# Will this change to a Trainium2 kernel pass its check?

The kernel runs 3 model parts in a row (beit, dsv2, gptneo) on the 8 cores of one Trainium2 chip. It is written with Tile and Bass and kept as a source tree under src/, which a build step joins into one file. The check builds it, runs it in the instruction-level simulator with the race detector on, and compares the outputs with a reference. The source before the change passes.

## The change

~~~diff
--- a/src/beit/stages.py
+++ b/src/beit/stages.py
@@ -45,10 +45,9 @@
     nc, tc, arena, c, s, t = k.nc, k.tc, k.arena, k.c, k.s, k.b
     done = {}
     with tc.tile_critical(name="beit_in", done=done):
-        nc.sync.wait_ge(s.pe, 1)
         sp = k.load(done, "dsv2.wqr", "dsv2.wqr")
         sp = stream.own(nc, s, done, dsv2_loads.own_tiles(k.d, k.ins, k.on_sp), k.d.wkvo, sp)
-        k.load(done, "beit.wo", "dsv2.grow", sp)
+        k.load(done, "beit.wo", "dsv2.lift", sp)
         warm(nc, arena, c, 5, 12)
         at = norm_in.run(nc, arena, c, t, s)
         done.update({(s.dve, at[2] - 1): [c.cols_a[:]], (s.dve, at[2]): [c.cols_b[:]]})
@@ -68,7 +67,7 @@
         with tc.tile_critical(name="beit_out", done=done):
             stream.behind(nc, t.mixr[:])
             k.load(done, "beit.wup", "beit.wdn")
-            warm(nc, arena, c, 6, 11)
+            warm(nc, arena, c, 6, 13)
             at = out_proj.project(nc, arena, c, t, s)
             warm(nc, arena, c, 6, 12)
             at = out_proj.norm(nc, arena, c, t, s, at)
--- a/src/common/order.py
+++ b/src/common/order.py
@@ -1,9 +1,9 @@
 ORDER = (
     "beit.x0", "beit.x1", "beit.x2", "beit.x3", "beit.wq", "beit.wk", "beit.wv", "beit.hank0", "beit.hank1",
-    "dsv2.wqr", "beit.wo", "beit.bor", "beit.lsr", "dsv2.cos", "dsv2.sin", "dsv2.grow",
+    "dsv2.wqr", "beit.wo", "beit.bor", "beit.lsr", "dsv2.cos", "dsv2.sin", "dsv2.grow", "dsv2.lift",
     "beit.wup", "beit.wdn",
     "dsv2.wg0",
-    "dsv2.lift", "gptneo.k0", "gptneo.k1", "dsv2.wo", "dsv2.wu0",
+    "gptneo.k0", "gptneo.k1", "dsv2.wo", "dsv2.wu0",
     "dsv2.wu4", "dsv2.wg2", "dsv2.wu2", "dsv2.wg1", "dsv2.wu1", "dsv2.sg1", "dsv2.su1", "dsv2.wd0", "dsv2.wd1", "dsv2.wd2", "dsv2.wd3",
     "gptneo.wk", "gptneo.wv",
     "gptneo.wq", "gptneo.v0", "gptneo.v1", "gptneo.wo",
--- a/src/dsv2/finish.py
+++ b/src/dsv2/finish.py
@@ -18,7 +18,7 @@
         nc.vector.wait_ge(*mark)
     return mark
 def add_up_on_pe(nc, arena, c, t, h, n, bank):
-    part, own, rows = {2: (t.yall2, t.y1n2, t.x2n[:, 2, 0:128]), 3: (t.yall3, t.y1n3, t.x2n[:, 2, 128:256])}[n]
+    part, own, rows = {1: (t.yall1, t.y1n1, t.x2n[:, 1, :]), 2: (t.yall2, t.y1n2, t.x2n[:, 2, 0:128]), 3: (t.yall3, t.y1n3, t.x2n[:, 2, 128:256])}[n]
     y = arena.bank(bank, part.shape[2])
     nc.vector.wait_ge(*h.mark("pe", accumulate(nc, y, ((c.eye[:], part[:, r, :]) for r in range(8)))))
     return h.mark("dve", nc.vector.tensor_tensor(own[:], y, rows, ALU.add))
--- a/src/dsv2/stages.py
+++ b/src/dsv2/stages.py
@@ -17,7 +17,7 @@
         done = {}
         with tc.tile_critical(name="dsv2_entry", done=done):
             nc.sync.wait_ge(s.pe, 3)
-            k.load(done, "dsv2.lift", "dsv2.wu0")
+            k.load(done, "gptneo.k0", "dsv2.wu0")
             warm(nc, arena, c, 1, 3)
             at = latents.norm(nc, arena, c, t, s)
             query.piece(nc, arena, t, 0)
@@ -43,20 +43,20 @@
                                  c.eye, c.ones, c.mask, *arena.banks])
         for n, (dst, src) in enumerate(zip((t.mix0, t.mix1, t.mix2, t.mix3), mix.sent(t))):
             gather(cc, n, dst[:], src[:])
-        gptneo.keys(k, 0)
+        for h in range(2):
+            gptneo.keys(k, h)
 def experts(k):
     nc, tc, arena, c, s, t = k.nc, k.tc, k.arena, k.c, k.s, k.d
     with tc.collective(replica_groups=EVERY, shared_outs=[x[:] for x in (*hidden.landed(t), t.ssall)], sems=5) as cc:
         done = {}
         with tc.tile_critical(name="dsv2_out", done=done):
-            warm(nc, arena, c, 3, 4)
+            warm(nc, arena, c, 3, 3)
             at = out_proj.run(nc, arena, c, t, s)
             done.update({(s.dve, 6): [t.xgs0[:]], (s.dve, 7): [t.xgs1[:]], (s.dve, 9): [t.xgs2[:]], (s.dve, 10): [t.xgs3[:]], (s.dve, 11): [t.x2T[:]]})
             settle(done, s, at, [t.wo, t.mix0, t.mix1, t.mix2, t.mix3, *landing(k), t.mine, t.resid, t.residg, c.cols_b, c.ones, c.eye,
                                  *[arena.banks[i] for i in (0, 1, 3, 4, 5)]])
         for n, (dst, src) in enumerate(zip(hidden.landed(t), out_proj.sent(t))):
             gather(cc, n, dst[:], src[:])
-        gptneo.keys(k, 1)
         done = {}
         with tc.tile_critical(name="dsv2_ss", done=done):
             at = out_proj.squares(nc, arena, c, t, s)
--- a/src/gptneo/stages.py
+++ b/src/gptneo/stages.py
@@ -31,20 +31,21 @@
         nc.vector.wait_ge(*of_q)
         nc.vector.wait_ge(*of_rst)
         of_qb = qkv.query(nc, arena, t, h)
-        summed1 = add_up(nc, d, h, d.yall1, 1)
         tile.fill(14)
         of_k, of_v = (qkv.project(nc, arena, t, h, s, name) for name in ("wk", "wv"))
         nc.vector.wait_ge(*of_k)
         of_prod = qkv.key(nc, arena, t, h)
         nc.vector.wait_ge(*of_v)
         of_vn = qkv.value(nc, arena, t, h)
+        nc.tensor.wait_ge(*tile.free[0])
+        summed1 = add_up_on_pe(nc, arena, c, d, h, 1, 0)
         k.tile = tile
-        for q in range(3):
+        for q in (1, 2):
             finish(done, tile.free[q], arena.banks[q])
         finish(done, tile.free[1], tile.sent(0))
         finish(done, tile.free[2], tile.sent(1))
-        finish(done, summed, d.yall0, d.y1n0, t.xb)
-        finish(done, summed1, d.yall1, d.y1n1, d.four, d.x2n)
+        finish(done, summed, d.yall0, d.y1n0, d.four, t.xb)
+        finish(done, summed1, d.yall1, d.y1n1, d.x2n, arena.banks[0])
         finish(done, of_rst, arena.banks[6])
         finish(done, of_qb, t.qb, t.qf, arena.banks[4])
         finish(done, of_prod, t.kn, t.prod, arena.banks[5])
~~~

## Review

The change moves dsv2.lift earlier in the load order, drops a wait on s.pe in beit_in, moves gptneo.keys(k, 1), and shifts the yall1 sum to the tensor engine. Which semaphores and loads surround the dropped wait in src/beit/stages.py?

~~~text
$ cat -n src/beit/stages.py | sed -n '1,80p'
1	from src.beit import attention as mix
2	from src.beit import finish, loads, mlp, norm_in, out_proj, qkv
3	from src.common import consts, stream
4	from src.common.exchange import EVERY, gather, scatter
5	from src.common.sems import settle
6	from src.common.warm import warm
7	from src.dsv2 import loads as dsv2_loads
8	from src.dsv2 import start as dsv2
9	def flat(x):
10	    return x[:].rearrange("p r k c -> p r (k c)")
11	def start(k):
12	    nc, c, s, t, d = k.nc, k.c, k.s, k.b, k.d
13	    nc.scalar.preload_act_table_set("natural_log_exp_and_others")
14	    done = {}
15	    with k.tc.tile_critical(name="loads_in", done=done):
16	        consts.load_first(nc, c, s, k.ins)
17	        k.load(done, "beit.x0", "beit.hank1")
18	        consts.load_columns(nc, c, s, k.ins)
19	        k.on_sp = nc.sync.partition_id()
20	        nc.sync.nop().then_inc(s.sp, 1)
21	        nc.scalar.nop().then_inc(s.act, 1)
22	        done.update({(s.sp, 10): [c.rows_a[:], c.rows_b[:]], (s.act, 1): [c.first[:]]})
23	    with k.tc.tile_critical(name="pid_dve", done={(s.dve, 1): []}):
24	        k.on_dve = nc.vector.partition_id()
25	        nc.vector.nop().then_inc(s.dve, 1)
26	    consts.build(nc, c)
27	    done = {}
28	    with k.tc.tile_critical(name="own", done=done):
29	        out_proj.choose(nc, c, t, s, k.on_dve)
30	        dsv2.choose(k)
31	        done.update({(s.dve, 2): [t.sel[:], c.eye[:]], (s.dve, 4): [d.mine[:]]})
32	def vectors(k):
33	    arena, c, s, t, done = k.arena, k.c, k.s, k.b, {}
34	    with k.tc.tile_critical(name="beit_vec", done=done):
35	        at = out_proj.vectors(k.nc, arena, c, t, s)
36	        settle(done, s, at, [t.lsa, t.lsr, t.bls, c.cols_a, c.ones, arena.banks[3]])
37	def own_rows(k):
38	    nc, s, t, done = k.nc, k.s, k.b, {}
39	    with k.tc.tile_critical(name="beit_own", done=done):
40	        out_proj.own_rows(nc, k.arena, t).then_inc(s.pe, 1)
41	        k.pid = nc.gpsimd.partition_id()
42	        nc.gpsimd.nop().then_inc(s.pool, 1)
43	        done.update({(s.pe, 1): [t.sel[:], t.x[:], k.arena.banks[5][:]], (s.pool, 1): []})
44	def attention(k):
45	    nc, tc, arena, c, s, t = k.nc, k.tc, k.arena, k.c, k.s, k.b
46	    done = {}
47	    with tc.tile_critical(name="beit_in", done=done):
48	        nc.sync.wait_ge(s.pe, 1)
49	        sp = k.load(done, "dsv2.wqr", "dsv2.wqr")
50	        sp = stream.own(nc, s, done, dsv2_loads.own_tiles(k.d, k.ins, k.on_sp), k.d.wkvo, sp)
51	        k.load(done, "beit.wo", "dsv2.grow", sp)
52	        warm(nc, arena, c, 5, 12)
53	        at = norm_in.run(nc, arena, c, t, s)
54	        done.update({(s.dve, at[2] - 1): [c.cols_a[:]], (s.dve, at[2]): [c.cols_b[:]]})
55	        at = qkv.run(nc, arena, c, t, s, at)
56	        at = mix.run(nc, arena, c, t, s, at)
57	        settle(done, s, at, [t.x, t.h, t.hT, t.stats, t.aggr, t.small, t.wq, t.wk, t.wv, t.qT, t.kT, t.v, t.p, t.pt, t.mixT, t.hank,
58	                             t.gb, c.eye, c.flip, c.ones, c.first, c.rows_a, c.rows_b, c.eps6, *arena.banks])
59	def feed_forward(k):
60	    nc, tc, arena, c, s, t = k.nc, k.tc, k.arena, k.c, k.s, k.b
61	    land = [t.mixr, *mlp.landing(t), t.yall0, t.yall1, t.yall2, t.yall3, *dsv2.landing(k), k.d.rall, k.d.wkv]
62	    with tc.collective(replica_groups=EVERY, shared_outs=[x[:] for x in land], sems=15) as cc:
63	        scatter(cc, 0, t.mixr[:], t.mixT[:], "R p (S c) -> S p R c")
64	        own_rows(k)
65	        vectors(k)
66	        dsv2.fold_query(k)
67	        done = {}
68	        with tc.tile_critical(name="beit_out", done=done):
69	            stream.behind(nc, t.mixr[:])
70	            k.load(done, "beit.wup", "beit.wdn")
71	            warm(nc, arena, c, 6, 11)
72	            at = out_proj.project(nc, arena, c, t, s)
73	            warm(nc, arena, c, 6, 12)
74	            at = out_proj.norm(nc, arena, c, t, s, at)
75	            done.update({(s.act, at[1] - 1): [t.hs0[:]], (s.dve, at[2] - 1): [t.hs1[:]], (s.act, at[1]): [t.hs2[:]], (s.dve, at[2]): [t.hs3[:]]})
76	            at = out_proj.turn_residual(nc, arena, c, t, s, at)
77	            settle(done, s, at, [t.mixr, t.wo, t.lsa, t.bor, t.x1, t.stats, t.aggr, t.small, t.hn, t.x1bT, t.bls, c.eye, c.eye32, c.halves, c.ones,
78	                                 c.cols_a, c.eps6, *[arena.banks[i] for i in (0, 2, 3, 4, 5, 6, 7)]])
79	        for p, (dst, src) in enumerate(zip(mlp.landing(t), (t.hs0, t.hs1, t.hs2, t.hs3))):
80	            gather(cc, (1, 2, 13, 14)[p], flat(dst), src[:].rearrange("p k c -> p (k c)"), hold=p == 3)
~~~

Line 48 was the sync wait on s.pe that stood ahead of dsv2.wqr and of every later load in beit_in. Hazards to settle: bytes of early loads shared with live tiles, and counts of load semaphores. The beit stages file showed the loads but not their placement. Which files of src are there?

~~~text
$ wc -l src/*
     1 src/NAME
    39 src/beit/attention.py
     3 src/beit/config.py
    55 src/beit/finish.py
    17 src/beit/loads.py
    46 src/beit/mlp.py
    72 src/beit/norm_in.py
    90 src/beit/out_proj.py
    59 src/beit/plan.py
    46 src/beit/qkv.py
   119 src/beit/stages.py
   206 src/build.py
    36 src/common/arena.py
    65 src/common/consts.py
    13 src/common/counts.py
     8 src/common/exchange.py
     6 src/common/norms.py
    11 src/common/order.py
    16 src/common/pe.py
    12 src/common/sems.py
    84 src/common/softmax.py
    20 src/common/stream.py
     3 src/common/warm.py
    28 src/dsv2/attention.py
     4 src/dsv2/config.py
    43 src/dsv2/down.py
    60 src/dsv2/experts.py
    24 src/dsv2/finish.py
    45 src/dsv2/latents.py
    23 src/dsv2/lift.py
    25 src/dsv2/loads.py
    68 src/dsv2/out_proj.py
    94 src/dsv2/plan.py
    29 src/dsv2/query.py
   128 src/dsv2/stages.py
    26 src/dsv2/start.py
    70 src/dsv2/weights.py
    42 src/gptneo/attention.py
     1 src/gptneo/config.py
    10 src/gptneo/loads.py
    28 src/gptneo/norm.py
    33 src/gptneo/out_proj.py
    30 src/gptneo/plan.py
    31 src/gptneo/qkv.py
    79 src/gptneo/stages.py
    15 src/gptneo/weights.py
     6 src/main.py
    50 src/schedule.py
    12 src/shards.py
  2031 total
~~~

The beit stages import stream, and the listing has src/common/stream.py. How does stream.issue count, and on which queue?

~~~text
$ cat -n src/common/stream.py | sed -n '1,20p'
1	from src.common.order import NUMBER, ORDER
2	from src.common.sems import RING
3	def issue(nc, s, loads, done, first, last, at=0):
4	    numbers = range(NUMBER[first], NUMBER[last] + 1)
5	    for i, n in enumerate(numbers):
6	        dst, src, tensor = loads[ORDER[n]]
7	        if n >= RING:
8	            nc.sync.wait_ge(s.ring[n % RING], 16 * (n // RING))
9	        nc.sync.dma_start(dst, src).then_inc(s.ring[n % RING], 16)
10	        nc.sync.nop().then_inc(s.sp, 1)
11	        done[(s.sp, at + i + 1)] = [tensor[:]]
12	    return at + len(numbers)
13	def behind(nc, x):
14	    nc.sync.keepalive_nop([nc.sync.lower_ap(x)])
15	def own(nc, s, done, pairs, tensor, at):
16	    for dst, src in pairs:
17	        nc.sync.dma_start(dst, src).then_inc(s.own, 16)
18	    nc.sync.nop().then_inc(s.sp, 1)
19	    done[(s.sp, at + 1)] = [tensor[:]]
20	    return at + 1
~~~

The listing named src/dsv2/plan.py. At which offsets and sizes do the dsv2 tiles lie, lift, wqr and grow among them?

~~~text
$ cat -n src/dsv2/plan.py | sed -n '1,80p'
1	from src.common.arena import BF16, F32
2	TABLE = {
3	    "dsv2.wqr": ("raw", 0, [128, 16, 384], BF16),
4	    "dsv2.wkv": ("raw", 12288, [128, 8, 576], BF16),
5	    "dsv2.wkvo": ("raw", 21504, [128, 2, 576], BF16),
6	    "dsv2.wkvs": ("raw", 23808, [128, 576], BF16),
7	    "dsv2.wqc": ("attn", 0, [128, 8, 512], BF16),
8	    "dsv2.lift": ("attn", 17408, [128, 4, 512], BF16),
9	    "dsv2.wo": ("attn", 21504, [128, 16, 256], BF16),
10	    "dsv2.wg": ("gate", 0, [128, 16, 880], BF16),
11	    "dsv2.wu": ("up", 0, [128, 16, 880], BF16),
12	    "dsv2.wd": ("down", 0, [128, 7, 2048], BF16),
13	    "dsv2.half": ("act", 2048, [128, 3, 384], F32),
14	    "dsv2.halfo": ("act", 2048, [128, 576], F32),
15	    "dsv2.gown": ("const", 9984, [128, 2], F32),
16	    "dsv2.mine": ("const", 10016, [128, 4], F32),
17	    "dsv2.qtab": ("const", 3200, [128, 384], F32),
18	    "dsv2.cs": ("const", 4736, [128, 3, 128], BF16),
19	    "dsv2.kcs": ("const", 5504, [64, 128], BF16),
20	    "dsv2.cst": ("const", 7296, [128, 2, 96], BF16),
21	    "dsv2.tab": ("const", 7680, [128, 384], BF16),
22	    "dsv2.town": ("const", 8448, [128, 64], BF16),
23	    "dsv2.grow": ("const", 8960, [1, 384], BF16),
24	    "dsv2.gates": ("const", 5760, [128, 2, 384], BF16),
25	    "dsv2.lsrc": ("const", 7296, [128, 5, 64], BF16),
26	    "dsv2.latn": ("const", 7936, [64, 512], BF16),
27	    "dsv2.krot": ("const", 8960, [64, 2, 64], BF16),
28	    "dsv2.ktmp": ("const", 9216, [64, 2, 64], F32),
29	    "dsv2.small": ("const", 9728, [128, 64], F32),
30	    "dsv2.hT0": ("attn", 8192, [128, 8, 2, 64], BF16),
31	    "dsv2.hT1": ("attn", 10240, [128, 8, 2, 64], BF16),
32	    "dsv2.hT2": ("attn", 12288, [128, 8, 2, 64], BF16),
33	    "dsv2.hT3": ("attn", 14336, [128, 8, 2, 64], BF16),
34	    "dsv2.rall": ("act", 0, [1, 8, 64], F32),
35	    "dsv2.rq": ("act", 2048, [128, 384], F32),
36	    "dsv2.lat": ("early", 8192, [128, 8, 5, 64], BF16),
37	    "dsv2.mix0": ("early", 13312, [128, 8, 256], BF16),
38	    "dsv2.mix1": ("early", 17408, [128, 8, 128], BF16),
39	    "dsv2.mix2": ("early", 19456, [128, 8, 256], BF16),
40	    "dsv2.mix3": ("early", 23552, [128, 8, 128], BF16),
41	    "dsv2.resid": ("early", 25600, [128, 6, 2, 64], BF16),
42	    "dsv2.qn": ("early", 27648, [128, 2, 384], BF16),
43	    "dsv2.qr": ("early", 29184, [128, 2, 384], BF16),
44	    "dsv2.kn": ("early", 30720, [128, 2, 384], BF16),
45	    "dsv2.v": ("early", 32256, [128, 3, 256], BF16),
46	    "dsv2.pt": ("early", 33792, [128, 2, 3, 384], BF16),
47	    "dsv2.p": ("early", 38400, [128, 3, 384], BF16),
48	    "dsv2.latv": ("act", 2048, [128, 4, 384], BF16),
49	    "dsv2.mixs0": ("act", 5120, [128, 256], BF16),
50	    "dsv2.mixs1": ("act", 5632, [128, 128], BF16),
51	    "dsv2.mixs2": ("act", 5888, [128, 256], BF16),
52	    "dsv2.mixs3": ("act", 6400, [128, 128], BF16),
53	    "dsv2.x2T": ("raw", 24576, [128, 2, 384], F32),
54	    "dsv2.residg": ("act", 6656, [128, 2, 384], BF16),
55	    "dsv2.xgs0": ("early", 35328, [128, 256], BF16),
56	    "dsv2.xgs1": ("early", 35840, [128, 256], BF16),
57	    "dsv2.xgs2": ("early", 36352, [128, 128], BF16),
58	    "dsv2.xgs3": ("early", 36608, [128, 128], BF16),
59	    "dsv2.sq": ("early", 36864, [128, 2, 384], BF16),
60	    "dsv2.ssrow": ("early", 38400, [1, 384], F32),
61	    "dsv2.x2n": ("act", 5376, [128, 3, 256], F32),
62	    "dsv2.x0": ("raw", 8192, [128, 8, 256], BF16),
63	    "dsv2.x1": ("raw", 12288, [128, 8, 256], BF16),
64	    "dsv2.x2": ("raw", 16384, [128, 8, 128], BF16),
65	    "dsv2.x3": ("raw", 18432, [128, 8, 128], BF16),
66	    "dsv2.xg0": ("early", 0, [128, 8, 384], BF16),
67	    "dsv2.xg1": ("early", 6144, [128, 8, 384], BF16),
68	    "dsv2.ssall": ("early", 40960, [8, 384], F32),
69	    "dsv2.rst": ("early", 27648, [128, 384], F32),
70	    "dsv2.rstg": ("early", 29184, [128, 2, 384], F32),
71	    "dsv2.t1": ("early", 32256, [128, 2, 384], F32),
72	    "dsv2.t2": ("early", 35328, [128, 2, 384], F32),
73	    "dsv2.sil": ("early", 38400, [128, 2, 384], BF16),
74	    "dsv2.hid": ("act", 0, [128, 7, 384], BF16),
75	    "dsv2.ysrc0": ("early", 13312, [128, 2048], BF16),
76	    "dsv2.ysrc1": ("early", 17408, [128, 2048], BF16),
77	    "dsv2.ysrc2": ("early", 21504, [128, 8, 128], BF16),
78	    "dsv2.ysrc3": ("early", 23552, [128, 8, 128], BF16),
79	    "dsv2.yall0": ("gate", 0, [128, 8, 256], BF16),
80	    "dsv2.yall1": ("gate", 4096, [128, 8, 256], BF16),
~~~

The gptneo stages, where the change moves the yall1 sum, are unread. What stands ahead of and behind it in gptneo.begin and in gptneo.keys?

~~~text
$ cat -n src/gptneo/stages.py | sed -n '1,79p'
1	from src.common.counts import Counts, finish
2	from src.common.exchange import gather
3	from src.common.sems import settle
4	from src.dsv2.down import Rows
5	from src.dsv2.finish import add_up, add_up_on_pe
6	from src.gptneo import attention as mix
7	from src.gptneo import norm, out_proj, qkv, weights
8	def keys(k, h):
9	    nc, arena, c, s, t = k.nc, k.arena, k.c, k.s, k.g
10	    done = {}
11	    with k.tc.tile_critical(name=f"gptneo_keys{h}", done=done):
12	        at = weights.turn_keys(nc, arena, c, t, s, h)
13	        settle(done, s, at, [t.kp, c.eye, *[arena.banks[i] for i in weights.BANKS]])
14	def begin(k):
15	    nc, arena, c, s, t, d, h, done = k.nc, k.arena, k.c, k.s, k.g, k.d, Counts(k.s), {}
16	    with k.tc.tile_critical(name="gptneo_qkv", done=done):
17	        nc.scalar.preload_act_table_set("natural_log_exp_and_others")
18	        tile = Rows(nc, arena, d, h, 2)
19	        norm.bias(nc, c, t, h)
20	        of_x = norm.sum_up(nc, arena, c, t, d, h)
21	        tile.fill(3)
22	        total = norm.over_features(nc, arena, c, h, 5, t.xT, of_x)
23	        of_hg, of_sq = norm.centre(nc, arena, c, t, h, total)
24	        tile.fill(4)
25	        nc.tensor.wait_ge(*of_hg)
26	        of_q = qkv.project(nc, arena, t, h, s, "wq")
27	        var = norm.over_features(nc, arena, c, h, 6, t.sq, of_sq)
28	        of_rst = norm.root(nc, arena, c, t, h, var)
29	        out_proj.base(nc, c, t, h)
30	        summed = add_up(nc, d, h, d.yall0, 0)
31	        nc.vector.wait_ge(*of_q)
32	        nc.vector.wait_ge(*of_rst)
33	        of_qb = qkv.query(nc, arena, t, h)
34	        summed1 = add_up(nc, d, h, d.yall1, 1)
35	        tile.fill(14)
36	        of_k, of_v = (qkv.project(nc, arena, t, h, s, name) for name in ("wk", "wv"))
37	        nc.vector.wait_ge(*of_k)
38	        of_prod = qkv.key(nc, arena, t, h)
39	        nc.vector.wait_ge(*of_v)
40	        of_vn = qkv.value(nc, arena, t, h)
41	        k.tile = tile
42	        for q in range(3):
43	            finish(done, tile.free[q], arena.banks[q])
44	        finish(done, tile.free[1], tile.sent(0))
45	        finish(done, tile.free[2], tile.sent(1))
46	        finish(done, summed, d.yall0, d.y1n0, t.xb)
47	        finish(done, summed1, d.yall1, d.y1n1, d.four, d.x2n)
48	        finish(done, of_rst, arena.banks[6])
49	        finish(done, of_qb, t.qb, t.qf, arena.banks[4])
50	        finish(done, of_prod, t.kn, t.prod, arena.banks[5])
51	        finish(done, of_vn, t.vn, t.rst, arena.banks[7])
52	        settle(done, s, h.last(), [d.y16all, d.hid, d.wd, t.xT, t.cen, t.hg, t.sq, t.wq, t.wk, t.wv,
53	                                   c.eye, c.ones, c.cols_a, c.cols_b, c.eps5])
54	def attend(k):
55	    nc, arena, c, s, t, d, h, done = k.nc, k.arena, k.c, k.s, k.g, k.d, Counts(k.s), {}
56	    with k.tc.tile_critical(name="gptneo_mix", done=done):
57	        tile, tile.h = k.tile, h
58	        of_sc = mix.scores(nc, arena, c, t, h, lambda: tile.fill(1))
59	        of_p, of_diag = mix.softmax(nc, arena, c, t, h, of_sc)
60	        tile.fill(6)
61	        of_mix = mix.mix(nc, arena, c, t, h, s, of_p, of_diag)
62	        of_os = out_proj.share(nc, arena, t, h, s, of_mix)
63	        finish(done, add_up_on_pe(nc, arena, c, d, h, 2, 1), d.yall2, d.y1n2, arena.banks[1])
64	        finish(done, tile.free[3], tile.sent(1), arena.banks[3])
65	        finish(done, of_os, t.os)
66	        settle(done, s, h.last(), [t.qb, t.prod, t.kp, t.sT, t.small, t.pe, t.p, t.diag, t.pT, t.vp, t.vn, t.mix, t.wo, d.x2n, d.hid, d.wd,
67	                                   c.eye, c.eye32, c.ones32, *[arena.banks[i] for i in (4, 5, 6, 7)]])
68	def sent(k, cc):
69	    t = k.g
70	    gather(cc, 9, t.oall[:], t.os[:].rearrange("p t j -> p (t j)"))
71	def seed(k):
72	    out_proj.seed(k.nc, k.arena, k.c, k.g)
73	    return [k.g.xb, k.c.eye32, k.arena.banks[6], k.arena.banks[7]]
74	def output(k):
75	    arena, s, t, h, done = k.arena, k.s, k.g, Counts(k.s), {}
76	    with k.tc.tile_critical(name="gptneo_out", done=done):
77	        out_proj.run(k.nc, arena, k.c, t, h)
78	        settle(done, s, h.last(), [t.oall, t.o, k.c.eye, arena.banks[6], arena.banks[7]])
79	    k.nc.scalar.dma_start(k.outs[2][:, :].flatten().rearrange("(b p f) -> p b f", b=2, p=128), t.o[:])
~~~

Where do gptneo.keys, dsv2_entry and the collectives stand in src/dsv2/stages.py?

~~~text
$ cat -n src/dsv2/stages.py | sed -n '1,80p'
1	from contextlib import contextmanager
2	from src.beit import stages as beit
3	from src.beit.finish import row_tiles as beit_rows
4	from src.common import stream
5	from src.common.counts import Counts, finish
6	from src.common.exchange import EVERY, gather, scatter
7	from src.common.sems import settle
8	from src.common.warm import warm
9	from src.dsv2 import attention as mix
10	from src.dsv2.start import landing
11	from src.dsv2.config import PARTS
12	from src.dsv2 import down as out_sums, experts as hidden, finish as total, latents, lift, out_proj, query
13	from src.gptneo import stages as gptneo
14	def attention(k):
15	    nc, tc, arena, c, s, t = k.nc, k.tc, k.arena, k.c, k.s, k.d
16	    with tc.collective(replica_groups=EVERY, shared_outs=[x[:] for x in (t.lat, t.mix0, t.mix1, t.mix2, t.mix3)], sems=5) as cc:
17	        done = {}
18	        with tc.tile_critical(name="dsv2_entry", done=done):
19	            nc.sync.wait_ge(s.pe, 3)
20	            k.load(done, "dsv2.lift", "dsv2.wu0")
21	            warm(nc, arena, c, 1, 3)
22	            at = latents.norm(nc, arena, c, t, s)
23	            query.piece(nc, arena, t, 0)
24	            query.piece(nc, arena, t, 1)
25	            at = latents.turn(nc, arena, c, t, s, at)
26	            done[(s.dve, at[2])] = [t.lsrc[:], arena.banks[0][:], arena.banks[7][:]]
27	            query.piece(nc, arena, t, 2)
28	            at = query.roots(nc, arena, c, t, s, at)
29	            done[(s.dve, at[2])] = [arena.banks[3][:]]
30	            at = query.last_piece(nc, arena, t, s, at)
31	            settle(done, s, at, [t.wqc, t.latn, t.ktmp, t.krot, t.kcs, t.small, *landing(k), t.rall, t.rq, t.qn, t.qr, t.qtab,
32	                                 c.eye, c.ones, c.ones32, c.cols_b, c.eps6, *[arena.banks[i] for i in (1, 2, 4, 5)]])
33	        gather(cc, 4, beit.flat(t.lat), t.lsrc[:].rearrange("p k c -> p (k c)"))
34	        beit.rows(k)
35	        done = {}
36	        with tc.tile_critical(name="dsv2_mix", done=done):
37	            warm(nc, arena, c, 1, 4)
38	            at = lift.run(nc, arena, c, t, s)
39	            at, left = mix.run(nc, arena, c, t, s, at)
40	            for n, x in enumerate(mix.sent(t)):
41	                finish(done, (s.act, left[n]), x)
42	            settle(done, s, at, [t.lat, t.latv, t.lift, t.kn, t.v, t.qn, t.qr, t.p, t.pt, t.small,
43	                                 c.eye, c.ones, c.mask, *arena.banks])
44	        for n, (dst, src) in enumerate(zip((t.mix0, t.mix1, t.mix2, t.mix3), mix.sent(t))):
45	            gather(cc, n, dst[:], src[:])
46	        gptneo.keys(k, 0)
47	def experts(k):
48	    nc, tc, arena, c, s, t = k.nc, k.tc, k.arena, k.c, k.s, k.d
49	    with tc.collective(replica_groups=EVERY, shared_outs=[x[:] for x in (*hidden.landed(t), t.ssall)], sems=5) as cc:
50	        done = {}
51	        with tc.tile_critical(name="dsv2_out", done=done):
52	            warm(nc, arena, c, 3, 4)
53	            at = out_proj.run(nc, arena, c, t, s)
54	            done.update({(s.dve, 6): [t.xgs0[:]], (s.dve, 7): [t.xgs1[:]], (s.dve, 9): [t.xgs2[:]], (s.dve, 10): [t.xgs3[:]], (s.dve, 11): [t.x2T[:]]})
55	            settle(done, s, at, [t.wo, t.mix0, t.mix1, t.mix2, t.mix3, *landing(k), t.mine, t.resid, t.residg, c.cols_b, c.ones, c.eye,
56	                                 *[arena.banks[i] for i in (0, 1, 3, 4, 5)]])
57	        for n, (dst, src) in enumerate(zip(hidden.landed(t), out_proj.sent(t))):
58	            gather(cc, n, dst[:], src[:])
59	        gptneo.keys(k, 1)
60	        done = {}
61	        with tc.tile_critical(name="dsv2_ss", done=done):
62	            at = out_proj.squares(nc, arena, c, t, s)
63	            done[(s.dve, 2)] = [t.x2T[:]]
64	            settle(done, s, at, [t.sq, t.ssrow, c.ones, c.eye, arena.banks[2], arena.banks[3]])
65	        gather(cc, 4, t.ssall[:], t.ssrow[:], "R p c -> S (R p) c")
66	    done = {}
67	    with tc.tile_critical(name="dsv2_x2rows", done=done):
68	        at = total.residual_rows(nc, arena, c, t, s)
69	        settle(done, s, at, [t.x2T, t.x2n, c.eye32, arena.banks[5], arena.banks[6]])
70	    done = {}
71	    with tc.tile_critical(name="dsv2_join", done=done):
72	        for n, x in enumerate(hidden.landed(t)):
73	            out = (t.xg0, t.xg1)[n % 2][:, :, PARTS[n // 2]]
74	            (nc.scalar.copy(out, x[:]) if n % 2 else nc.vector.tensor_copy(out, x[:])).then_inc((s.dve, s.act)[n % 2], 1)
75	        done.update({(s.dve, 1): [t.x0[:]], (s.act, 1): [t.x1[:]], (s.dve, 2): [t.x2[:], t.xg0[:]], (s.act, 2): [t.x3[:], t.xg1[:]]})
76	    done = {}
77	    with tc.tile_critical(name="dsv2_up", done=done):
78	        stream.behind(nc, t.x0[:])
79	        k.load(done, "dsv2.wu4", "gptneo.wv")
80	        warm(nc, arena, c, 7, 3)
~~~

The stages file showed dsv2_entry waiting on pe 3 and then loading from dsv2.lift to dsv2.wu0. Hazards open: lift bytes attn 17408 and up, bank 0 for the yall1 sum, ring numbers. The bank 0 question is open: Rows owns the fills and free marks. Which banks, waits and evacuations does src/dsv2/down.py give tile.fill and tile.free?

~~~text
$ cat -n src/dsv2/down.py | sed -n '1,43p'
1	import concourse.bass as bass
2	from concourse import mybir
3	from src.common.order import NUMBER
4	from src.common.pe import accumulate
5	from src.common.sems import RING
6	from src.dsv2.config import HID_TILES
7	ALU = mybir.AluOpType
8	def last_tokens(nc, arena, t, s, pid):
9	    out = arena.bank(4, 256)
10	    for part in ("wd0", "wd1", "wd2", "wd3"):
11	        load = NUMBER["dsv2." + part]
12	        nc.tensor.wait_ge(s.ring[load % RING], 16 * (load // RING + 1))
13	    for j in range(16):
14	        mm = accumulate(nc, out[:, j * 16:(j + 1) * 16],
15	                        ((t.wd[0:n, kk, j * 128:(j + 1) * 128], t.hid[0:n, kk, 368:384]) for kk, n in enumerate(HID_TILES)))
16	    mm.then_inc(s.pe, 1)
17	    nc.vector.wait_ge(s.pe, 1)
18	    nc.vector.tensor_copy(t.y16s[:], out.rearrange("p (j t) -> p j t", j=16)).then_inc(s.dve, 1)
19	    own = t.y16s[:, bass.ds(pid * 2, 2), :]
20	    nc.gpsimd.wait_ge(s.dve, 1)
21	    nc.gpsimd.tensor_tensor(own, own, t.x2T[:, :, 368:384], ALU.add).then_inc(s.pool, 1)
22	    return 1, 0, 1, 1
23	class Rows:
24	    def __init__(self, nc, arena, t, h, a):
25	        self.nc, self.arena, self.t, self.h, self.a = nc, arena, t, h, a
26	        self.todo = [(q, kk) for q in range(4) for kk in range(7)]
27	        self.free = []
28	    def fill(self, n=28):
29	        nc, t, h = self.nc, self.t, self.h
30	        for q, kk in self.todo[:n]:
31	            k, bank = HID_TILES[kk], self.arena.bank(q)
32	            mm = nc.tensor.matmul(bank, t.hid[0:k, kk, self.a * 128:(self.a + 1) * 128], self.features(t.wd[0:k, kk, :], q),
33	                                  start=kk == 0, stop=kk == 6)
34	            if kk == 6:
35	                nc.scalar.wait_ge(*h.mark("pe", mm))
36	                dst = self.features(self.sent()[:], q) if self.a < 2 else self.sent(q // 2)[:, :, q % 2 * 64:q % 2 * 64 + 64]
37	                self.free.append(h.mark("act", nc.scalar.copy(dst, bank if self.a < 2 else bank.rearrange("p (s c) -> p s c", s=8))))
38	        del self.todo[:n]
39	    def features(self, x, q):
40	        return x[:, q * 512:(q + 1) * 512] if self.a < 2 else x.rearrange("p (s n c) -> p n s c", s=8, n=4)[:, q, :, :]
41	    def sent(self, half=0):
42	        t = self.t
43	        return (t.ysrc0, t.ysrc1, (t.ysrc2, t.ysrc3)[half])[self.a]
~~~

The fold is unread. Who reads wqr and writes wqc, and what does landing declare in src/dsv2/start.py?

~~~text
$ cat -n src/dsv2/start.py | sed -n '1,26p'
1	import concourse.bass as bass
2	from src.common.sems import settle
3	from src.dsv2 import config, weights
4	def choose(k):
5	    nc, s, t = k.nc, k.s, k.d
6	    nc.vector.memset(t.mine[:], 0.0).then_inc(s.dve, 1)
7	    nc.vector.wait_ge(s.dve, 3)
8	    nc.vector.memset(t.mine[:, bass.ds(k.on_dve % 4, 1)], 1.0).then_inc(s.dve, 1)
9	def fold_own(k):
10	    s, t, done = k.s, k.d, {}
11	    with k.tc.tile_critical(name="dsv2_fold", done=done):
12	        at = weights.fold_own(k.nc, k.c, t, s, k.on_dve)
13	        settle(done, s, at, [t.gown, t.halfo, t.wkvo, t.wkvs, k.c.cols_b])
14	def fold_query(k):
15	    s, t, done = k.s, k.d, {}
16	    with k.tc.tile_critical(name="dsv2_fold_q", done=done):
17	        at = weights.fold_query(k.nc, k.c, t, s)
18	        settle(done, s, at, [t.half, t.wqr, t.wqc, k.c.cols_b])
19	def tables(k):
20	    s, t, done = k.s, k.d, {}
21	    with k.tc.tile_critical(name="dsv2_tables", done=done):
22	        at = weights.tables(k.nc, k.arena, k.c, t, s, config.SCALE, k.on_dve)
23	        settle(done, s, at, [t.cs, t.cst, t.kcs, t.tab, t.town, t.grow, t.gates, t.qtab, k.c.eye, k.c.ones,
24	                             *[k.arena.banks[i] for i in (1, 6, 7)]])
25	def landing(k):
26	    return k.d.hT0, k.d.hT1, k.d.hT2, k.d.hT3
~~~

The reads showed that 3+4+14=21 matmuls reach the copies of banks 0, 1 and 2 before gptneo_qkv ends. What does sems.py give as RING, settle and the shared semaphores?

~~~text
$ cat -n src/common/sems.py | sed -n '1,12p'
1	RING = 24
2	class Sems:
3	    def __init__(self, tc):
4	        self.pe, self.act, self.dve, self.pool, self.sp = (tc.alloc_semaphore(n) for n in ("pe", "act", "dve", "pool", "sp"))
5	        self.own = tc.alloc_semaphore("own")
6	        self.first = tc.alloc_semaphore("first")
7	        self.cols_a, self.cols_b = tc.alloc_semaphore("cols_a"), tc.alloc_semaphore("cols_b")
8	        self.ring = [tc.alloc_semaphore(f"ring{i}") for i in range(RING)]
9	def settle(done, s, at, tensors):
10	    for sem, value in zip((s.pe, s.act, s.dve, s.pool), at):
11	        if value:
12	            done.setdefault((sem, value), []).extend(x[:] for x in tensors)
~~~

The ring size is 24, and from the printed ORDER gptneo.k0 keeps number 20 and dsv2.wu0 keeps 23, below the ring wait. Which lines in src wait on or name the ring, own and sp semaphores, and which tables lie in attn or raw?

~~~text
$ grep -rnE 'ring\[|s\.own|s\.sp|"attn"|\("raw"|k\.load\(|NUMBER\[|nc\.sync' src
src/gptneo/plan.py:3:    "gptneo.kp": ("raw", 0, [128, 2, 16, 128], BF16),
src/gptneo/plan.py:4:    "gptneo.vp": ("raw", 8192, [128, 2, 16, 128], BF16),
src/gptneo/plan.py:5:    "gptneo.wq": ("raw", 16384, [128, 16, 256], BF16),
src/gptneo/plan.py:6:    "gptneo.wk": ("attn", 0, [128, 16, 256], BF16),
src/gptneo/plan.py:7:    "gptneo.wv": ("attn", 8192, [128, 16, 256], BF16),
src/gptneo/plan.py:8:    "gptneo.wo": ("attn", 16384, [128, 2, 2048], BF16),
src/gptneo/attention.py:29:    for load in (NUMBER["gptneo.v0"], NUMBER["gptneo.v1"]):
src/gptneo/attention.py:30:        nc.tensor.wait_ge(s.ring[load % RING], 16 * (load // RING + 1))
src/gptneo/weights.py:6:    load = NUMBER[f"gptneo.k{h}"]
src/gptneo/weights.py:7:    nc.tensor.wait_ge(s.ring[load % RING], 16 * (load // RING + 1))
src/gptneo/out_proj.py:11:    load = NUMBER["gptneo.wo"]
src/gptneo/out_proj.py:12:    nc.tensor.wait_ge(s.ring[load % RING], 16 * (load // RING + 1))
src/gptneo/qkv.py:9:    w, load = getattr(t, name), NUMBER["gptneo." + name]
src/gptneo/qkv.py:10:    nc.tensor.wait_ge(s.ring[load % RING], 16 * (load // RING + 1))
src/schedule.py:26:        self.nc.sync.dma_start(dst, src)
src/common/arena.py:10:    "attn": (95744, 29696),
src/common/stream.py:4:    numbers = range(NUMBER[first], NUMBER[last] + 1)
src/common/stream.py:8:            nc.sync.wait_ge(s.ring[n % RING], 16 * (n // RING))
src/common/stream.py:9:        nc.sync.dma_start(dst, src).then_inc(s.ring[n % RING], 16)
src/common/stream.py:10:        nc.sync.nop().then_inc(s.sp, 1)
src/common/stream.py:11:        done[(s.sp, at + i + 1)] = [tensor[:]]
src/common/stream.py:14:    nc.sync.keepalive_nop([nc.sync.lower_ap(x)])
src/common/stream.py:17:        nc.sync.dma_start(dst, src).then_inc(s.own, 16)
src/common/stream.py:18:    nc.sync.nop().then_inc(s.sp, 1)
src/common/stream.py:19:    done[(s.sp, at + 1)] = [tensor[:]]
src/common/consts.py:52:            nc.sync.dma_start(rows[at:at + n, :], ins[key][:].rearrange("(k p) -> k p", p=P)).then_inc(sem, 16)
src/common/softmax.py:21:            sb, pn, k = arena.bank(ring[(n + 1) % len(ring)], widths[n + 1]), p[:, (n + 1) % 3, 0:widths[n + 1]], 4 * n + 4
src/beit/stages.py:17:        k.load(done, "beit.x0", "beit.hank1")
src/beit/stages.py:19:        k.on_sp = nc.sync.partition_id()
src/beit/stages.py:20:        nc.sync.nop().then_inc(s.sp, 1)
src/beit/stages.py:22:        done.update({(s.sp, 10): [c.rows_a[:], c.rows_b[:]], (s.act, 1): [c.first[:]]})
src/beit/stages.py:48:        nc.sync.wait_ge(s.pe, 1)
src/beit/stages.py:49:        sp = k.load(done, "dsv2.wqr", "dsv2.wqr")
src/beit/stages.py:50:        sp = stream.own(nc, s, done, dsv2_loads.own_tiles(k.d, k.ins, k.on_sp), k.d.wkvo, sp)
src/beit/stages.py:51:        k.load(done, "beit.wo", "dsv2.grow", sp)
src/beit/stages.py:70:            k.load(done, "beit.wup", "beit.wdn")
src/beit/stages.py:87:            k.load(done, "dsv2.wg0", "dsv2.wg0")
src/beit/norm_in.py:13:    load, var, rstd = NUMBER[f"beit.x{i}"], t.aggr[:, i, 1:2], t.small[:, i:i + 1]
src/beit/norm_in.py:14:    nc.vector.wait_ge(s.ring[load % RING], 16 * (load // RING + 1))
src/beit/norm_in.py:22:    load, total, minus, squares = NUMBER["beit.x3"], t.small[:, 4:5], t.small[:, 5:6], t.small[:, 6:7]
(89 lines in all)
~~~

Gptneo.k0 lies over wqr in raw 0. The moved gptneo.keys(k, 1) is equally open. Which banks, ring waits and engines does turn_keys use for half 1?

~~~text
$ cat -n src/gptneo/weights.py | sed -n '1,15p'
1	from src.common.order import NUMBER
2	from src.common.pe import empty, turn
3	from src.common.sems import RING
4	BANKS = (6, 7)
5	def turn_keys(nc, arena, c, t, s, h):
6	    load = NUMBER[f"gptneo.k{h}"]
7	    nc.tensor.wait_ge(s.ring[load % RING], 16 * (load // RING + 1))
8	    for n in range(4):
9	        if n >= 2:
10	            nc.tensor.wait_ge(*((s.act, n - 1) if h else ((s.dve, s.act)[n % 2], n // 2)))
11	        tp = arena.bank16(BANKS[n % 2])
12	        turn(nc, tp, (t.kp[:, h, 4 * n + i, :] for i in range(4)), c.eye).then_inc(s.pe, 1)
13	        (nc.vector, nc.scalar)[n % 2 or h].wait_ge(s.pe, n + 1)
14	        empty(nc, s, n % 2 == 1 or h, t.kp[:, h, 4 * n:4 * n + 4, :], tp[:, 0:512].rearrange("p (b s) -> p b s", b=4))
15	    return (4, 4, 0, 0) if h else (4, 2, 2, 0)
~~~

The last grep over src was cut before the readers in the dsv2 files. How do the readers of dsv2 loads, dsv2.lift among them, name their ring waits?

~~~text
$ grep -rnE 'NUMBER\[|ring\[|s\.own|arrived|loaded' src/dsv2
src/dsv2/down.py:11:        load = NUMBER["dsv2." + part]
src/dsv2/down.py:12:        nc.tensor.wait_ge(s.ring[load % RING], 16 * (load // RING + 1))
src/dsv2/experts.py:11:        load = NUMBER["dsv2." + load]
src/dsv2/experts.py:12:        nc.tensor.wait_ge(s.ring[load % RING], 16 * (load // RING + 1))
src/dsv2/lift.py:7:    load = NUMBER["dsv2.lift"]
src/dsv2/lift.py:8:    nc.tensor.wait_ge(s.ring[load % RING], 16 * (load // RING + 1))
src/dsv2/weights.py:12:    load = NUMBER["dsv2.wqr"]
src/dsv2/weights.py:14:        engine.wait_ge(s.ring[load % RING], 16 * (load // RING + 1))
src/dsv2/weights.py:34:        engine.wait_ge(s.own, 32)
src/dsv2/weights.py:43:        load = NUMBER["dsv2." + name]
src/dsv2/weights.py:44:        engine.wait_ge(s.ring[load % RING], 16 * (load // RING + 1))
src/dsv2/out_proj.py:25:    load = NUMBER["dsv2.wo"]
src/dsv2/out_proj.py:26:    nc.tensor.wait_ge(s.ring[load % RING], 16 * (load // RING + 1))
~~~

The dsv2 grep gives ring waits by name. Does the check pass with ring slots, raw and attn bytes, bank 0 and the section order worked through?

## Verdict

1. The change drops SP's pe wait in beit_in, loads dsv2.lift there, runs gptneo_keys1 earlier and sums yall1 on PE in bank 0.
2. Bytes: lift is attn 17408 to 21504; wqc ends at 8192 and hT at 16384, dsv2.wo starts at 21504. Gptneo.wo shares bytes with lift, but Tile orders it behind dsv2_mix, which lists lift. Wqr lies in raw 0 to 12288; wkvo, loaded in the same section, starts at raw 21504. Tile orders k0 behind dsv2_fold_q, which lists wqr.
3. Ring: lift becomes 16, wup 17, wdn 18, wg0 19; k0 to wu0 keep 20 to 23. The readers shown use NUMBER. Gptneo.wo (40) waits for 16 on slot 16, now lift's, and is ordered after lift's reader.
4. Keys1: k1 is issued in dsv2_entry, behind k0 and without a ring wait; turn_keys waits for its slot and uses banks 6 and 7. Kp ends at raw 8192, where x0 starts. No cycle appears.
5. Bank 0, the weightiest risk: 3+4+14=21 fills create free[0] to free[2], the first 7 of them free[0]; PE waits for that ACT copy before accumulate, DVE waits for PE, and summed1 lists bank 0, yall1, y1n1 and x2n. Four is finished at summed. Key and value keep their own DVE waits.
6. Open: bodies of latents, squares and warm were not read; likely harmless. The kernel likely passes.

Forecast: passes.

## The check

~~~text
tile_stack_beit_dsv2_gptneo.py: 47 modules, 1873 lines
Relative error of output 0 in the simulator: 3.510e-03
Relative error of output 1 in the simulator: 5.922e-03
Relative error of output 2 in the simulator: 6.524e-03
1 passed
~~~

## What the pass rests on

The changed kernel passed. The candidate is the PE wait on tile.free[0] before the yall1 sum in bank 0. Which engines do centre, root and over_features use, so that another wait may order PE behind the ACT copy?

~~~text
$ cat -n src/gptneo/norm.py | sed -n '1,28p'
1	from concourse import mybir
2	from src.common.consts import first_column
3	from src.common.pe import accumulate
4	ALU = mybir.AluOpType
5	ACT = mybir.ActivationFunctionType
6	def over_tokens(cols, name):
7	    at = first_column(name)
8	    return cols[:, at:at + 16].unsqueeze(2).broadcast_to([128, 16, 16])
9	def bias(nc, c, t, h):
10	    at = first_column("gptneo_b_a")
11	    return h.mark("dve", nc.vector.tensor_copy(t.hg[:, :, 16], c.cols_b[:, at:at + 16]))
12	def sum_up(nc, arena, c, t, d, h):
13	    x = arena.bank(4, 256)
14	    nc.vector.wait_ge(*h.mark("pe", accumulate(nc, x, ((c.eye[:], d.y16all[:, r, :]) for r in range(8)))))
15	    return h.mark("dve", nc.vector.tensor_copy(t.xT[:], x.rearrange("p (k t) -> p k t", k=16)))
16	def over_features(nc, arena, c, h, bank, x, ready):
17	    nc.tensor.wait_ge(*ready)
18	    return h.mark("pe", accumulate(nc, arena.bank(bank, 16), ((c.ones[:], x[:, k, :]) for k in range(16))))
19	def centre(nc, arena, c, t, h, total):
20	    nc.vector.wait_ge(*total)
21	    sums = arena.bank(5, 16).unsqueeze(1).broadcast_to([128, 16, 16])
22	    nc.vector.wait_ge(*h.mark("dve", nc.vector.scalar_tensor_tensor(t.cen[:], sums, -1.0 / 2048, t.xT[:], ALU.mult, ALU.add)))
23	    of_hg = h.mark("dve", nc.vector.tensor_tensor(t.hg[:, :, 0:16], t.cen[:], over_tokens(c.cols_b, "gptneo_g_a"), ALU.mult))
24	    return of_hg, h.mark("dve", nc.vector.tensor_tensor(t.sq[:], t.cen[:], t.cen[:], ALU.mult))
25	def root(nc, arena, c, t, h, var):
26	    nc.scalar.wait_ge(*var)
27	    nc.scalar.wait_ge(*h.mark("act", nc.scalar.activation(t.rst[:], arena.bank(6, 16), ACT.Ln, bias=c.eps5[:], scale=1.0 / 2048)))
28	    return h.mark("act", nc.scalar.activation(t.rst[:], t.rst[:], ACT.Exp, scale=-0.5))
~~~

Which unordered accesses does the race detector name?

~~~text
$ grep -rnE '[Rr]ace detector|RaceCondition|happens.before|vector clock' docs
(library or docs, not printed)
~~~

Which lines of the changed gptneo_qkv section surround the wait, so that the patch can take away that wait and nothing else?

~~~text
$ cat -n src/gptneo/stages.py | sed -n '24,54p'
24	        tile.fill(4)
25	        nc.tensor.wait_ge(*of_hg)
26	        of_q = qkv.project(nc, arena, t, h, s, "wq")
27	        var = norm.over_features(nc, arena, c, h, 6, t.sq, of_sq)
28	        of_rst = norm.root(nc, arena, c, t, h, var)
29	        out_proj.base(nc, c, t, h)
30	        summed = add_up(nc, d, h, d.yall0, 0)
31	        nc.vector.wait_ge(*of_q)
32	        nc.vector.wait_ge(*of_rst)
33	        of_qb = qkv.query(nc, arena, t, h)
34	        tile.fill(14)
35	        of_k, of_v = (qkv.project(nc, arena, t, h, s, name) for name in ("wk", "wv"))
36	        nc.vector.wait_ge(*of_k)
37	        of_prod = qkv.key(nc, arena, t, h)
38	        nc.vector.wait_ge(*of_v)
39	        of_vn = qkv.value(nc, arena, t, h)
40	        nc.tensor.wait_ge(*tile.free[0])
41	        summed1 = add_up_on_pe(nc, arena, c, d, h, 1, 0)
42	        k.tile = tile
43	        for q in (1, 2):
44	            finish(done, tile.free[q], arena.banks[q])
45	        finish(done, tile.free[1], tile.sent(0))
46	        finish(done, tile.free[2], tile.sent(1))
47	        finish(done, summed, d.yall0, d.y1n0, d.four, t.xb)
48	        finish(done, summed1, d.yall1, d.y1n1, d.x2n, arena.banks[0])
49	        finish(done, of_rst, arena.banks[6])
50	        finish(done, of_qb, t.qb, t.qf, arena.banks[4])
51	        finish(done, of_prod, t.kn, t.prod, arena.banks[5])
52	        finish(done, of_vn, t.vn, t.rst, arena.banks[7])
53	        settle(done, s, h.last(), [d.y16all, d.hid, d.wd, t.xT, t.cen, t.hg, t.sq, t.wq, t.wk, t.wv,
54	                                   c.eye, c.ones, c.cols_a, c.cols_b, c.eps5])
~~~

The norm lines showed sum_up accumulating on PE and copying on DVE, centre on DVE, root on ACT, and over_features making PE wait for its argument ready; the docs grep named PsumBankConflict for accesses of two engines to one bank and quadrant that nothing orders. Does the run still pass without the wait on tile.free[0]?

In src/gptneo/stages.py line 40 makes PE wait for tile.free[0], the mark of the ACT copy that empties bank 0. Behind it add_up_on_pe accumulates yall1 into the same bank. The PE waits read between that copy and the sum are on of_hg and of_sq, both marked by DVE ahead of the copy's matmul, and on load rings. Without line 40 the PE write of bank 0 has no order behind the ACT read, so the race detector should stop the run, although the copy has likely ended long before.

~~~diff
--- a/src/gptneo/stages.py
+++ b/src/gptneo/stages.py
@@ -37,7 +37,6 @@
         of_prod = qkv.key(nc, arena, t, h)
         nc.vector.wait_ge(*of_v)
         of_vn = qkv.value(nc, arena, t, h)
-        nc.tensor.wait_ge(*tile.free[0])
         summed1 = add_up_on_pe(nc, arena, c, d, h, 1, 0)
         k.tile = tile
         for q in (1, 2):
~~~

The build should succeed and the simulator's race detector should stop the run with a data race, RaceCondition or PsumBankConflict, between the ACT copy out of bank 0 and a PE matmul of the yall1 sum into bank 0.

~~~text
tile_stack_beit_dsv2_gptneo.py: 47 modules, 1872 lines
E   concourse.bass_interp.WorkerRaceCondition: Worker process crashed during simulation: 1 (exit code 1)
E   Worker 1 raised bass_rust.PsumBankConflict: PSUM bank conflict (core 0): PE WRITE(bank0) and the earlier Activation READ(bank0) both use PSUM bank 0, partitions 0-31, and nothing orders them: the earlier instruction is Activation instruction #114 and engine PE is only synchronized with Activation instructions through #113. Two engines may not access one 2048-byte PSUM bank within the same 32-partition quadrant at the same time, reads included and whether or not their bytes overlap (here partitions 0-127 on Activation and 0-127 on PE): the bank is one single-ported RAM per partition and the hardware does not arbitrate. On trn2 the NEFF runs to completion and NRT reports TRAINIUM_NC_ERROR_TYPE_PSUM_COLLISION (NRT_EXEC_COMPLETED_WITH_ERR, code 1004), a colliding read can return corrupted data and a colliding Activation or DVE write is mostly dropped; measured for every pairing of a PE write, an Activation read or write and a DVE read or write in one block, clean across quadrants and across banks. Order the two with a semaphore wait, or put them on different banks. (neuron-cc's sched
E   Prior Instruction I-2579 : ACT TensorCopy wait:S[act]>=110 out=[dt.bfloat16@timed_kernel/dsv2.ysrc2_238_set:[[1024, 128], [128, 8], [1, 64]]] in=[dt.float32@bank0_set:[[512, 128], [1, 512]]]  update:S[act]++1 layer=timed_kernel
E   Current Instruction I-2743 :  PE Matmult wait:S[DMAHOSTGEN3_88]>=128 out=[dt.float32@bank0_set:[[512, 128], [1, 256]]] in=[dt.bfloat16@timed_kernel/dsv2.yall1_241_set:[[2048, 128], [1, 256]], dt.bfloat16@timed_kernel/const.eye_94_set:[[128, 128], [1, 128]]] start_tensor_calc=True stop_tensor_calc=False tile_size=(128, 128) tile_position=(0, 0)  layer=timed_kernel
E   Prior READ AP: PhysicalAccessPattern(ap=[[512, 128], [1, 512]], offset=0, dtype=dt.float32, dynamic_ap_info=None, memref='bank0', memsetref='bank0_set', shape_register=None, bass_ap=None)
E   Current WRITE AP: PhysicalAccessPattern(ap=[[512, 128], [1, 256]], offset=0, dtype=dt.float32, dynamic_ap_info=None, memref='bank0', memsetref='bank0_set', shape_register=None, bass_ap=None)
E   Prior Instruction Traceback:
E     File "test_sim_stack_beit_dsv2_gptneo.py", line 1161, in test_tile_stack_beit_dsv2_gptneo
E       _rtest()
E     File "test_sim_stack_beit_dsv2_gptneo.py", line 867, in test_tile_stack_beit_dsv2_gptneo
E       _ret = tile_stack_beit_dsv2_gptneo_kernel(tc, ins, outs)
E     File "src/main.py:6, in tile_stack_beit_dsv2_gptneo_kernel
E       schedule__run(tc, ins, outs)
E     File "src/schedule.py:41, in schedule__run
E       gptneo_stages__begin(k)
E     File "src/gptneo/stages.py:24, in gptneo_stages__begin
E       tile.fill(4)
E     File "src/dsv2/down.py:37, in fill
E       self.free.append(h.mark("act", nc.scalar.copy(dst, bank if self.a < 2 else bank.rearrange("p (s c) -> p s c", s=8))))
E   Current Instruction Traceback:
E     File "test_sim_stack_beit_dsv2_gptneo.py", line 1161, in test_tile_stack_beit_dsv2_gptneo
E       _rtest()
E     File "test_sim_stack_beit_dsv2_gptneo.py", line 867, in test_tile_stack_beit_dsv2_gptneo
E       _ret = tile_stack_beit_dsv2_gptneo_kernel(tc, ins, outs)
E     File "src/main.py:6, in tile_stack_beit_dsv2_gptneo_kernel
E       schedule__run(tc, ins, outs)
E     File "src/schedule.py:41, in schedule__run
E       gptneo_stages__begin(k)
E     File "src/gptneo/stages.py:40, in gptneo_stages__begin
E       summed1 = dsv2_finish__add_up_on_pe(nc, arena, c, d, h, 1, 0)
E     File "src/dsv2/finish.py:23, in dsv2_finish__add_up_on_pe
E       nc.vector.wait_ge(*h.mark("pe", common_pe__accumulate(nc, y, ((c.eye[:], part[:, r, :]) for r in range(8)))))
E     File "src/common/pe.py:4, in common_pe__accumulate
E       mm = nc.tensor.matmul(out, w, x, start=i == 0, stop=i == len(terms) - 1)
1 failed
~~~

## Why

The changed kernel passed. In gptneo_qkv of src/gptneo/stages.py, PE now accumulates d.yall1 into bank 0, whose q=0 result Rows.fill in src/dsv2/down.py has ACT copy out; nc.tensor.wait_ge(*tile.free[0]) puts the sum's first matmul behind that copy. With just this wait removed, the run stopped with PsumBankConflict on core 0: PE was synchronized with ACT through instruction #113, and the copy was #114. That run isolates this one wait. The earlier load of dsv2.lift, the dropped wait on s.pe in beit_in, the earlier gptneo.keys(k, 1) and the changed warm counts were covered by the pass together; no run isolates them.

In these runs, the yall1 sum on PE in bank 0 held with PE waiting for ACT's copy out of that bank, and failed with that wait alone removed.

Read before the verdict: src/beit/stages.py:1-80, src/common/stream.py:1-20, src/dsv2/plan.py:1-80, src/gptneo/stages.py:1-79, src/dsv2/stages.py:1-80, src/dsv2/down.py:1-43, src/dsv2/start.py:1-26, src/common/sems.py:1-12, src/gptneo/weights.py:1-15.
